# Will this change to a Trainium2 kernel pass its check?

The kernel runs 3 model parts in a row (switch, bloom560, glmedge) on the 8 cores of one Trainium2 chip. It is written with Tile and Bass and kept as a source tree under src/, which a build step joins into one file. The check builds it, runs it in the instruction-level simulator with the race detector on, and compares the outputs with a reference. The source before the change passes.

## The change

~~~diff
--- a/src/glmedge/mlp.py
+++ b/src/glmedge/mlp.py
@@ -50,8 +50,11 @@
                 act.wait(v, gate)
                 ticks.append(dve(v.tensor_tensor(hid[:, lo:hi], a.gate3[:, lo:hi], a.bank(5 + first // 4)[:, 0 : hi - lo], op=ALU.mult)))
     return ticks
-def down(k, hid):
+def down(k, hid, rounded):
     nc, a, pe = k.nc, k.a, k.pe
+    k.dve.wait(nc.tensor, rounded)
+    for n in range(2):
+        residual(k, n)
     for n, cols in enumerate(PIECES):
         out = a.bank(BANKS[n])[:, 0 : cols.stop - cols.start]
         for m in range(FT):
--- a/src/glmedge/sections.py
+++ b/src/glmedge/sections.py
@@ -6,7 +6,7 @@
 def feed(k):
     with section(
         k, "glm_mlp",
-        pe="ps w3g w3u x4n x4 hid3 wd3 ident",
+        pe="ps w3g w3u x4n x4 hid3 wd3 ident pick3 y1b_0 y1b_1",
         act="ps gate3 x4 zeros",
         dve="ps gate3 hid3",
     ):
@@ -17,13 +17,13 @@
         turned = mlp.turn(k)
         bloom_mlp.down(k, 0, 1, range(10, FT))
         bloom_mlp.round_own(k, 1, bloom_mlp.add_partial(k, 1))
+        rounded = k.dve.n
         finished(k, k.pe, "hid2", "pr_1", "wd2_2", "wd2_3")
-        mlp.down(k, mlp.gate_up(k, turned))
+        mlp.down(k, mlp.gate_up(k, turned), rounded)
 def finish(k):
     with section(k, "glm_sum", pe="ps same16 parts3_0 parts3_1 parts3_2 parts3_3 parts3_4 pick3 y1b_0 y1b_1", act="ps zeros", dve="ps"):
         touch(k, spare=6)
         for n in range(2):
-            mlp.residual(k, n)
             mlp.add_up(k, n)
         for n in range(2, 5):
             mlp.residual(k, n)
--- a/src/switch/attention.py
+++ b/src/switch/attention.py
@@ -12,7 +12,7 @@
         self.s, self.p, self.pt, self.nat, self.negm, self.rec, self.back = a.s1, a.p1, a.pt1, a.nat1, a.negm1, a.rec1, a.flip
         self.tokens, self.ones, self.ready = tokens, ones, ready
     def v(self, n):
-        self.v1[n] = qkv.values(self.k, n, qkv.project_v(self.k, n, self.tokens, range(4)), self.ones)
+        self.v1[n] = qkv.values(self.k, n, qkv.project_v(self.k, n, self.tokens, range(0 if n else 2, 4)), self.ones)
     def second_q(self):
         k = self.k
         tick = qkv.queries(k, 1, qkv.project(k, qkv.Q, 1, self.tokens), on_act=False)
--- a/src/switch/sections.py
+++ b/src/switch/sections.py
@@ -76,12 +76,13 @@
         for b in range(3):
             x.out(1, b)
         second_k = qkv.project(k, qkv.K, 1, x)
+        k.pool.wait(nc.tensor, got_w[qkv.V])
+        qkv.project_v(k, 0, x, range(2))
         k.pool.wait(nc.vector, first)
         own = qkv.own(k, 0, queries)
         keys.append(qkv.keys(k, 1, second_k, on_act=True))
         for ticket in got_b:
             nc.vector.wait_ge(*ticket)
-        k.pool.wait(nc.tensor, got_w[qkv.V])
         attention.Attention(k, x, ones, {0: [*keys, (k.dve, own)]}, late).run()
 def dispatch(k):
     a = k.a
~~~

## Review

The change touches src/glmedge/mlp.py. This read asks how residual, down and add_up use banks, start flags and waits before the change.

~~~text
$ cat -n src/glmedge/mlp.py | sed -n '1,80p'
1	from src.common.arena import BF
2	from src.common.columns import eight
3	from src.common.kernel import ACTF, ALU
4	from src.common.order import finished
5	from src.glmedge.config import FT, KT, PIECES
6	BANKS = (2, 7, 3, 4, 5)
7	class Fold:
8	    def __init__(self, k, w):
9	        self.k, self.w, self.ticks = k, w, {}
10	    def multiply(self, tiles=range(KT), on_dve=False):
11	        k, s, v, w = self.k, self.k.nc.scalar, self.k.nc.vector, self.w
12	        for t in tiles:
13	            x, g = w[:, 0, t, :], eight(k.a, "glmedge_g_m", t)
14	            self.ticks[t] = (k.dve, k.dve(v.tensor_scalar_mul(x, x, g))) if on_dve else (k.act, k.act(s.activation(x, x, ACTF.Copy, scale=g)))
15	    def add(self, tiles=range(KT), done=0):
16	        k, v, w = self.k, self.k.nc.vector, self.w
17	        for t in tiles:
18	            if t >= done:
19	                counter, tick = self.ticks[t]
20	                counter.wait(v, tick)
21	            last = v.scalar_tensor_tensor(w[:, 0, t, :], w[:, 1, t, :], eight(k.a, "glmedge_g_m", t, 1), w[:, 0, t, :], op0=ALU.mult, op1=ALU.add)
22	        k.dve(last)
23	def turn(k):
24	    nc, a, act = k.nc, k.a, k.act
25	    ticks = []
26	    for half, bank in enumerate((5, 6)):
27	        out = a.bank(bank, dtype=BF)[:, 0:512]
28	        for t in range(4):
29	            last = nc.tensor.transpose(out[:, 128 * t : 128 * t + 128], a.x4n[:, 4 * half + t :: KT], a.ident[:])
30	        k.pe.wait(nc.scalar, k.pe(last))
31	        ticks.append(act(nc.scalar.copy(a.x4[:, 4 * half : 4 * half + 4, :], out.rearrange("p (k r) -> p k r", k=4))))
32	    return ticks
33	def gate_up(k, turned):
34	    nc, a, pe, v, s, dve, act = k.nc, k.a, k.pe, k.nc.vector, k.nc.scalar, k.dve, k.act
35	    hid = a.hid3[:].rearrange("p m t -> p (m t)")
36	    ticks = []
37	    for i, w in enumerate((a.w3g, a.w3u)):
38	        for first, n in ((0, 4), (4, 2)):
39	            for m in range(first, first + n):
40	                out = a.bank(3 + 2 * i + first // 4)[:, 128 * (m % 4) : 128 * (m % 4) + 128]
41	                for t in range(KT):
42	                    act.wait(nc.tensor, turned[i or t // 4])
43	                    last = nc.tensor.matmul(out, w[:, 0, t, m::FT], a.x4[:, t, :], start=t == 0, stop=t == KT - 1)
44	            tick = pe(last)
45	            pe.wait(v if i else s, tick)
46	            lo, hi = 128 * first, 128 * (first + n)
47	            if i == 0:
48	                gate = act(s.activation(a.gate3[:, lo:hi], a.bank(3 + first // 4)[:, 0 : hi - lo], ACTF.Silu))
49	            else:
50	                act.wait(v, gate)
51	                ticks.append(dve(v.tensor_tensor(hid[:, lo:hi], a.gate3[:, lo:hi], a.bank(5 + first // 4)[:, 0 : hi - lo], op=ALU.mult)))
52	    return ticks
53	def down(k, hid):
54	    nc, a, pe = k.nc, k.a, k.pe
55	    for n, cols in enumerate(PIECES):
56	        out = a.bank(BANKS[n])[:, 0 : cols.stop - cols.start]
57	        for m in range(FT):
58	            k.dve.wait(nc.tensor, hid[m // 4])
59	            last = nc.tensor.matmul(out, a.hid3[:, m, :], a.wd3[:, m, cols], start=m == 0, stop=m == FT - 1)
60	        eng, c, copy = (nc.scalar, k.act, nc.scalar.copy) if n % 2 else (nc.vector, k.dve, nc.vector.tensor_copy)
61	        pe.wait(eng, pe(last))
62	        c(copy(getattr(a, f"part3_{n}")[:], out), by=2)
63	        finished(k, c, f"part3_{n}", before=1)
64	def rows(n):
65	    return slice(32 * (n // 2), 32 * (n // 2) + 16)
66	def pieces(k):
67	    return [(getattr(k.a, f"y2_{n}")[rows(n), :], cols) for n, cols in enumerate(PIECES)]
68	def total(k, n):
69	    return k.a.bank(n % 2)[rows(n), 0 : PIECES[n].stop - PIECES[n].start]
70	def residual(k, n):
71	    cols, y1b = slice(PIECES[n].start % 1024, (PIECES[n].stop - 1) % 1024 + 1), (k.a.y1b_0, k.a.y1b_1)
72	    k.nc.tensor.matmul(total(k, n), k.a.pick3[0:32, :], y1b[cols.start // 512][0:32, cols.start % 512 : (cols.stop - 1) % 512 + 1], start=True, stop=False)
73	def add_up(k, n):
74	    nc, a = k.nc, k.a
75	    tick = k.pe(nc.tensor.matmul(total(k, n), a.same16[:], getattr(a, f"parts3_{n}")[:], start=False, stop=True))
76	    eng, c, copy = (nc.scalar, k.act, nc.scalar.copy) if n % 2 else (nc.vector, k.dve, nc.vector.tensor_copy)
77	    k.pe.wait(eng, tick)
78	    c(copy(getattr(a, f"y2_{n}")[rows(n), :], total(k, n)), by=2)
79	    finished(k, c, f"y2_{n}", before=1)
~~~

The change touches src/glmedge/sections.py. This read asks which sections declare which tiles and in which order the work runs.

~~~text
$ cat -n src/glmedge/sections.py | sed -n '1,60p'
1	from src.bloom560 import mlp as bloom_mlp
2	from src.bloom560.config import FT
3	from src.common.order import finished, section
4	from src.common.warm import touch
5	from src.glmedge import mlp
6	def feed(k):
7	    with section(
8	        k, "glm_mlp",
9	        pe="ps w3g w3u x4n x4 hid3 wd3 ident",
10	        act="ps gate3 x4 zeros",
11	        dve="ps gate3 hid3",
12	    ):
13	        touch(k, act="y2_1 y2_3", dve="y2_0 y2_2 y2_4", spare=None)
14	        finished(k, k.act, "y2_1", "y2_3")
15	        finished(k, k.dve, "y2_0", "y2_2", "y2_4")
16	        k.nc.scalar.preload_act_table_set("silu_and_others")
17	        turned = mlp.turn(k)
18	        bloom_mlp.down(k, 0, 1, range(10, FT))
19	        bloom_mlp.round_own(k, 1, bloom_mlp.add_partial(k, 1))
20	        finished(k, k.pe, "hid2", "pr_1", "wd2_2", "wd2_3")
21	        mlp.down(k, mlp.gate_up(k, turned))
22	def finish(k):
23	    with section(k, "glm_sum", pe="ps same16 parts3_0 parts3_1 parts3_2 parts3_3 parts3_4 pick3 y1b_0 y1b_1", act="ps zeros", dve="ps"):
24	        touch(k, spare=6)
25	        for n in range(2):
26	            mlp.residual(k, n)
27	            mlp.add_up(k, n)
28	        for n in range(2, 5):
29	            mlp.residual(k, n)
30	        for n in range(2, 5):
31	            mlp.add_up(k, n)
~~~

The change touches src/switch/sections.py. This read asks what the attention section issues around the moved wait for the V weights.

~~~text
$ cat -n src/switch/sections.py | sed -n '1,80p'
1	from itertools import chain
2	from src.bloom560 import load as bloom_load
3	from src.bloom560 import prepare
4	from src.common import columns, constants
5	from src.common.norm import LN_EXP
6	from src.common.order import finished, section
7	from src.common.stream import landed, rest
8	from src.common.warm import touch, warm
9	from src.switch import attention, experts, front, load, outproj, qkv, route
10	def attend(k):
11	    nc, a = k.nc, k.a
12	    with section(
13	        k, "switch_attention",
14	        pe="ps ident zeros six x1all h1t w_raw qa1 qb1 k1 p1 pt1 v1 nat1 flip",
15	        act="ps x1all junk_s r1 colv h1t qf1 k1 v1 s1 negm1 p1 pt1 mix1b",
16	        dve="ps counti row16 colv x1all junk_v r1 h1t side k1 qf1 qa1 qb1 bias_a bias_b s1 negm1 pt1 rec1 nat1 mix1b",
17	        pool=constants.ALL + " w_raw six wext2 v1 got1a wo1",
18	    ):
19	        got_s = columns.load_sixes(k)
20	        nc.scalar.preload_act_table_set(LN_EXP)
21	        first = constants.begin(k)
22	        k.pool.wait(nc.tensor, first)
23	        warm(k, 3, 12)
24	        got_i = k.load_index()
25	        got_x = front.load_x(k, 0, 2) | front.load_x(k, 2, 2)
26	        got_w = qkv.load_w(k, qkv.K)
27	        got_x |= front.load_x(k, 4, 4)
28	        got_w |= qkv.load_w(k, qkv.Q, qkv.V)
29	        k.pid, k.pid_sp = k.find(nc.vector, got_i), k.find(nc.sync, got_i)
30	        k.half, k.half_sp = k.pid % 2, k.pid_sp % 2
31	        got_w = qkv.own_first(k, got_w, k.find(nc.gpsimd, got_i) % 2)
32	        x = front.Tokens(k, got_x)
33	        for i in range(4):
34	            x.square(i)
35	            if i % 2:
36	                x.rstd(i // 2)
37	        nc.tensor.wait_ge(*got_s)
38	        sixes = columns.turn_sixes(k, a.bank(1))
39	        for i in range(4):
40	            x.scale(i)
41	            if i % 2:
42	                x.turn(i // 2)
43	        gain = columns.copy_sixes(k, a.bank(1), sixes)
44	        warm(k, 3, 5)
45	        got_b = load.load_bias(k)
46	        load.load_out_projection(k)
47	        load.load_own_tokens(k)
48	        route.load_gates(k)
49	        load.load_expert(k, "gate")
50	        columns.load_rest(k)
51	        load.load_expert(k, "up")
52	        for engine in (nc.scalar, nc.vector):
53	            k.dve.wait(engine, gain)
54	        for b in (1, 0, 2):
55	            x.out(0, b)
56	        k.pool.wait(nc.tensor, got_w[qkv.K])
57	        first_k = qkv.project(k, qkv.K, 0, x)
58	        k.pool.wait(nc.tensor, got_w[qkv.Q])
59	        first_q = qkv.project(k, qkv.Q, 0, x)
60	        for i in range(4, 8):
61	            x.square(i)
62	        x.rstd(2)
63	        x.rstd(3)
64	        for i in range(4, 8):
65	            x.scale(i)
66	            if i % 2:
67	                x.turn(i // 2)
68	        k.dve.wait(nc.gpsimd, k.dve.n)
69	        ones = k.pool(nc.gpsimd.memset(a.v1[:, :, :, 64:65], 1.0))
70	        late = constants.build(k)
71	        k.pool.wait(nc.gpsimd, k.pool(nc.gpsimd.memset(a.got1a[:], 0.0)))
72	        k.pool.wait(nc.gpsimd, k.pool(nc.gpsimd.memset(a.wo1[64:128, 4:8, :], 0.0)))
73	        prepare.zero(k)
74	        keys = [qkv.keys(k, 0, first_k, on_act=True)]
75	        queries = qkv.queries(k, 0, first_q, on_act=True)
76	        for b in range(3):
77	            x.out(1, b)
78	        second_k = qkv.project(k, qkv.K, 1, x)
79	        k.pool.wait(nc.vector, first)
80	        own = qkv.own(k, 0, queries)
~~~

The change touches src/switch/attention.py. This read asks where the attention run makes the first call of v.

~~~text
$ cat -n src/switch/attention.py | sed -n '1,80p'
1	from src.common.order import finished
2	from src.common.softmax import Units, spread
3	from src.switch import qkv
4	class Attention(Units):
5	    units = [(0, i, 1024) for i in range(8)] + [(1, i, 1024) for i in range(4)]
6	    on_dve = (1, 3, 5, 7, 9)
7	    def __init__(self, k, tokens, ones, ready, late):
8	        super().__init__(k)
9	        self.late, self.v1 = late, {}
10	        a = k.a
11	        self.key, self.values = a.k1, a.v1
12	        self.s, self.p, self.pt, self.nat, self.negm, self.rec, self.back = a.s1, a.p1, a.pt1, a.nat1, a.negm1, a.rec1, a.flip
13	        self.tokens, self.ones, self.ready = tokens, ones, ready
14	    def v(self, n):
15	        self.v1[n] = qkv.values(self.k, n, qkv.project_v(self.k, n, self.tokens, range(4)), self.ones)
16	    def second_q(self):
17	        k = self.k
18	        tick = qkv.queries(k, 1, qkv.project(k, qkv.Q, 1, self.tokens), on_act=False)
19	        self.ready[4] = [(k.dve, qkv.own(k, 1, tick))]
20	    def shared_q(self):
21	        self.ready[8] = [(self.k.dve, qkv.shared(self.k))]
22	    def score(self, u):
23	        for counter, tick in self.ready.get(u, ()):
24	            counter.wait(self.k.nc.tensor, tick)
25	        super().score(u)
26	    def turn(self, u, *only):
27	        if u < 2:
28	            self.k.act.wait(self.k.nc.tensor, self.v1[u])
29	        super().turn(u, *only)
30	    def mix(self, u):
31	        if u == 0:
32	            self.k.act.wait(self.k.nc.tensor, self.v1[1])
33	        super().mix(u)
34	    def send(self, first, n, on_act=False):
35	        k = self.k
36	        k.pool.wait(k.nc.tensor, self.late)
37	        super().send(first, n, on_act)
38	        if first == 4:
39	            finished(k, k.act, "mix1a")
40	            finished(k, k.dve, "mix1a")
41	    def q(self, head, tile):
42	        return (self.k.a.qb1 if head else self.k.a.qa1)[:, 128 * tile : 128 * tile + 128]
43	    def bias(self, head, tile, n):
44	        table, at = (self.k.a.bias_b, 128 * (3 - tile)) if head else (self.k.a.bias_a, 128 * (7 - tile))
45	        return table[:, at : at + n]
46	    def weights(self, p, j):
47	        return p[:, 512 * (j // 4) + j % 4 : 512 * (j // 4) + 512 : 4]
48	    def sent(self, g, i, n, turned, on_act):
49	        a = self.k.a
50	        return spread(a.mix1a[0:64, :, 64 * g : 64 * g + 64] if g < 2 else a.mix1b[64:128, :, :], i, n, turned)
51	    def run(self):
52	        super().run({
53	            (1, "score"): lambda: self.v(0), (2, "score"): lambda: self.v(1), (3, "score"): self.second_q, (6, "mix"): self.shared_q,
54	        })
~~~

The reads showed the order of issue and that parts 0 and 1 of project_v(0) move before the attention run, while parts 2 and 3 stay in it. Open: which bank project_v uses and who else writes it. This read asks for the banks in src/switch/qkv.py.

~~~text
$ cat -n src/switch/qkv.py | sed -n '1,56p'
1	import concourse.bass as bass
2	from src.common.kernel import ACTF
3	from src.switch.config import KT
4	Q, K, V = range(3)
5	def natural(half):
6	    return half.rearrange("p (i t q) -> p t q i", i=4, q=32)
7	def tiles(half, back=False):
8	    x = half.rearrange("p (t u) -> p t u", t=4)
9	    return (x[:, :, ::-1] if back else x).rearrange("p t (q i) -> p t q i", i=4)
10	def load_w(k, *names):
11	    a, ins = k.a, k.ins
12	    return {m: k.stream.load(a.w_raw, a.w_raw[:, m, :, :], ins[f"switch_w_{'qkv'[m]}"][:, :].rearrange("(p k) c -> p k c", p=128)) for m in names}
13	def own_first(k, got, half):
14	    g, w, ticks = k.nc.gpsimd, k.a.w_raw, {}
15	    for m in (K, Q, V):
16	        g.wait_ge(*got[m])
17	        ticks[m] = k.pool(g.tensor_copy(w[:, m, :, 0:64], w[:, m, :, bass.ds(half * 128, 64)]))
18	    return ticks
19	def heads(k, m, t):
20	    return k.a.w_raw[:, m, t, 0:128]
21	def project(k, m, n, tokens):
22	    nc, a = k.nc, k.a
23	    for t in range(KT):
24	        tokens.wait(nc.tensor, "out", n, t)
25	        last = nc.tensor.matmul(a.bank({Q: 6, K: 2}[m] + n), heads(k, m, t), a.h1t[:, t, 512 * n : 512 * n + 512], start=t == 0, stop=t == KT - 1)
26	    return k.pe(last)
27	def keys(k, n, projected, on_act):
28	    nc, out, in_ = k.nc, tiles(k.a.k1[:, 512 * n : 512 * n + 512]), natural(k.a.bank(2 + n))
29	    eng, c, copy = (nc.scalar, k.act, nc.scalar.copy) if on_act else (nc.vector, k.dve, nc.vector.tensor_copy)
30	    k.pe.wait(eng, projected)
31	    return c, c(copy(out, in_))
32	def queries(k, n, projected, on_act):
33	    nc, out, in_ = k.nc, tiles(k.a.qf1[:, 512 * n : 512 * n + 512], back=True), natural(k.a.bank(6 + n))
34	    eng, c = (nc.scalar, k.act) if on_act else (nc.vector, k.dve)
35	    k.pe.wait(eng, projected)
36	    return c, c(eng.activation(out, in_, ACTF.Copy, scale=0.125) if on_act else eng.tensor_scalar_mul(out, in_, 0.125))
37	def own(k, n, ready):
38	    cols = slice(512 * n, 512 * n + 512)
39	    ready[0].wait(k.nc.vector, ready[1])
40	    return k.dve(k.nc.vector.tensor_scalar_mul(k.a.qa1[:, cols], k.a.qf1[:, cols], k.a.side[:, 0:1]))
41	def shared(k):
42	    return k.dve(k.nc.vector.tensor_scalar_mul(k.a.qb1[:], k.a.qf1[:, bass.ds(k.half * 512, 512)], k.a.side[:, 1:2]))
43	VALUES = (4, 5)
44	def project_v(k, n, tokens, parts):
45	    nc, a = k.nc, k.a
46	    for i in parts:
47	        at = 512 * n + 128 * i
48	        for t in range(KT):
49	            tokens.wait(nc.tensor, "out", n, t)
50	            last = nc.tensor.matmul(a.bank(VALUES[n])[:, 128 * i : 128 * i + 128], a.h1t[:, t, at : at + 128], heads(k, V, t), start=t == 0, stop=t == KT - 1)
51	    return k.pe(last)
52	def values(k, n, projected, ones):
53	    a, s = k.a, k.nc.scalar
54	    k.pe.wait(s, projected)
55	    k.pool.wait(s, ones)
56	    return k.act(s.copy(a.v1[:, 4 * n : 4 * n + 4, :, 0:64], a.bank(VALUES[n]).rearrange("p (i h c) -> p i h c", i=4, h=2)))
~~~

Units, the parent of Attention, was named in the import. This read asks which banks score, turn and mix use.

~~~text
$ cat -n src/common/softmax.py | sed -n '1,78p'
1	from src.common.arena import BF
2	from src.common.kernel import ACTF, ALU
3	from src.common.warm import warm
4	COLUMNS = (slice(0, 65), slice(65, 130))
5	def spread(half, i, n, turned):
6	    if n == 4:
7	        return [(half.rearrange("p s (b j) -> p b s j", b=2), turned.rearrange("p (b s j) -> p b s j", b=2, s=8))]
8	    pairs, at = [], 0
9	    while n:
10	        m, b, s = 2 - i % 2 if n > 1 else 1, i // 2, 4 * (i % 2)
11	        pairs.append((half[:, s : s + 4 * m, 32 * b : 32 * b + 32], turned[:, at : at + 128 * m].rearrange("p (s j) -> p s j", j=32)))
12	        i, n, at = i + m, n - m, at + 128 * m
13	    return pairs
14	class Units:
15	    key = values = s = p = pt = nat = negm = rec = back = None
16	    units = on_dve = ()
17	    fill = ()
18	    def __init__(self, k):
19	        self.k, self.t, self.last = k, {}, len(self.units) - 1
20	    def wait(self, engine, *key):
21	        counter, tick = self.t[key]
22	        counter.wait(engine, tick)
23	    def place(self, u):
24	        return self.units[u][1] % 4
25	    def mixed(self, u):
26	        return (6 + u // 4 % 2 if u < self.last else 7 - u // 4 % 2), self.place(u)
27	    def halves(self, u):
28	        n = self.units[u][2] // 128
29	        mid = (n + 1) // 2 if u == self.last else n
30	        return [(i, lo, hi, bank) for i, lo, hi, bank in ((0, 0, mid, 4 + u % 2), (1, mid, n, 0)) if lo < hi]
31	    def score(self, u):
32	        k, nc, (head, tile, n) = self.k, self.k.nc, self.units[u]
33	        if u >= 2:
34	            self.wait(nc.tensor, "max", u - 2)
35	        out = k.a.bank(2 * (u % 2), 2)
36	        if u in self.fill:
37	            warm(k, 2 * (u % 2), 1)
38	        for x in range(0, n, 512):
39	            last = nc.tensor.matmul(out[:, x : min(n, x + 512)], self.q(head, tile), self.key[:, x : min(n, x + 512)], start=True, stop=True)
40	        self.t["score", u] = k.pe, k.pe(last)
41	    def maximum(self, u):
42	        k, v, (head, tile, n) = self.k, self.k.nc.vector, self.units[u]
43	        self.wait(v, "score", u)
44	        if u >= 2:
45	            self.wait(v, "exp", u - 2, 0)
46	        self.t["max", u] = k.dve, k.dve(v.tensor_tensor_reduce(
47	            out=self.s[:, u % 2, 0:n], in0=k.a.bank(2 * (u % 2), 2)[:, 0:n], in1=self.bias(head, tile, n), scale=-1.0, scalar=3.0e38,
48	            op0=ALU.add, op1=ALU.min, accum_out=self.negm[:, u : u + 1],
49	        ))
50	    def exp(self, u):
51	        k, s = self.k, self.k.nc.scalar
52	        self.wait(s, "max", u)
53	        if u >= 2:
54	            self.wait(s, "turn", u - 2, 0)
55	        for i, lo, hi, _ in self.halves(u):
56	            x = slice(128 * lo, 128 * hi)
57	            self.t["exp", u, i] = k.act, k.act(s.activation(self.p[:, u % 2, x], self.s[:, u % 2, x], ACTF.Exp, bias=self.negm[:, u : u + 1], scale=-1.0))
58	    def turn(self, u, only=slice(None)):
59	        k, nc = self.k, self.k.nc
60	        for i, lo, hi, bank in self.halves(u)[only]:
61	            self.wait(nc.tensor, "exp", u, i)
62	            if u >= 2:
63	                self.wait(nc.tensor, *(("max", u - 1) if i else ("copy", u - 2, 0)))
64	            for j in range(lo, hi):
65	                last = nc.tensor.transpose(k.a.bank(bank, dtype=BF)[:, 128 * (j - lo) : 128 * (j - lo) + 128], self.weights(self.p[:, u % 2, :], j), k.a.ident[:])
66	            self.t["turn", u, i] = k.pe, k.pe(last)
67	    def copy(self, u):
68	        k, nc = self.k, self.k.nc
69	        on_dve = u in self.on_dve or u == self.last
70	        eng, c, copy = (nc.vector, k.dve, nc.vector.tensor_copy) if on_dve else (nc.scalar, k.act, nc.scalar.copy)
71	        for i, lo, hi, bank in self.halves(u):
72	            self.wait(eng, "turn", u, i)
73	            if u >= 2 and not i:
74	                self.wait(eng, "mix", u - 2)
75	            self.t["copy", u, i] = c, c(copy(self.pt[:, u % 2, 128 * lo : 128 * hi], k.a.bank(bank, dtype=BF)[:, 0 : 128 * (hi - lo)]))
76	    def mix(self, u):
77	        k, nc, (bank, place), taken = self.k, self.k.nc, self.mixed(u), COLUMNS[self.units[u][0]]
78	        if u % 4 == 0 and u >= 8:
~~~

Lines 32 to 77 of src/switch/sections.py use front.Tokens. This read asks which banks Tokens.turn and Tokens.out use and what they wait on.

~~~text
$ cat -n src/switch/front.py | sed -n '1,55p'
1	from src.common.arena import BF
2	from src.common.columns import six
3	from src.common.kernel import ACTF
4	from src.common.norm import mean_square
5	from src.switch.config import D, EPS, KT
6	TURNED = (0, 4, 5)
7	ON_ACT = (1, 3, 4, 5)
8	def load_x(k, first, n):
9	    half, i = first // 4, first % 4
10	    x = k.ins["switch_x"][512 * half : 512 * half + 512, :].rearrange("(p i) f -> p i f", i=4)
11	    return dict.fromkeys(range(first, first + n), k.stream.load(k.a.x1all, k.a.x1all[:, first : first + n, :], x[:, i : i + n, :]))
12	class Tokens:
13	    def __init__(self, k, got):
14	        self.k, self.got, self.ticks, self.squared = k, got, {}, {}
15	    def wait(self, engine, *key):
16	        counter, tick = self.ticks[key]
17	        counter.wait(engine, tick)
18	    def square(self, i):
19	        nc, a = self.k.nc, self.k.a
20	        eng, c, junk = (nc.scalar, self.k.act, a.junk_s) if i in ON_ACT else (nc.vector, self.k.dve, a.junk_v)
21	        eng.wait_ge(*self.got[i])
22	        if eng in self.squared:
23	            c.wait(eng, self.squared[eng])
24	        self.squared[eng] = c(mean_square(nc, eng, junk[:], a.x1all[:, i, :], D, a.r1[:, i : i + 1]))
25	        self.ticks["square", i] = c, self.squared[eng]
26	    def rstd(self, j):
27	        a, s, act = self.k.a, self.k.nc.scalar, self.k.act
28	        r = a.r1[:, 2 * j : 2 * j + 2]
29	        for i in (2 * j, 2 * j + 1):
30	            self.wait(s, "square", i)
31	        act.wait(s, act(s.activation(r, r, ACTF.Ln, bias=EPS)))
32	        self.ticks["rstd", j] = act, act(s.activation(r, r, ACTF.Exp, scale=-0.5))
33	    def scale(self, i):
34	        x, v = self.k.a.x1all[:, i, :], self.k.nc.vector
35	        self.wait(v, "rstd", i // 2)
36	        self.ticks["scale", i] = self.k.dve, self.k.dve(v.tensor_scalar_mul(x, x, self.k.a.r1[:, i : i + 1]))
37	    def turn(self, j):
38	        a, nc, n = self.k.a, self.k.nc, j // 2
39	        for i in (2 * j, 2 * j + 1):
40	            self.wait(nc.tensor, "scale", i)
41	        for c in range(KT):
42	            if j == 2:
43	                self.wait(nc.tensor, "out", 0, c | 1)
44	            for i in (2 * j, 2 * j + 1):
45	                at = 512 * (c % 2) + 128 * (i % 4)
46	                last = nc.tensor.transpose(a.bank(TURNED[c // 2], dtype=BF)[:, at : at + 128], a.x1all[:, i, c::KT], a.ident[:])
47	            if j % 2 and c % 2:
48	                self.ticks["turned", n, c // 2] = self.k.pe, self.k.pe(last)
49	    def out(self, n, b):
50	        a, nc = self.k.a, self.k.nc
51	        eng, counter = (nc.scalar, self.k.act) if b == 1 else (nc.vector, self.k.dve)
52	        self.wait(eng, "turned", n, b)
53	        for c in (2 * b, 2 * b + 1):
54	            out, in_, g = a.h1t[:, c, 512 * n : 512 * n + 512], a.bank(TURNED[b], dtype=BF)[:, 512 * (c % 2) :][:, 0:512], six(a, "switch_g_a", c)
55	            self.ticks["out", n, c] = counter, counter(eng.activation(out, in_, ACTF.Copy, scale=g) if b == 1 else eng.tensor_scalar_mul(out, in_, g))
~~~

The glm_mlp section calls bloom_mlp.down, add_partial and round_own. This read asks which banks and tiles those touch.

~~~text
$ cat -n src/bloom560/mlp.py | sed -n '1,62p'
1	from src.bloom560.config import FT, KT
2	from src.bloom560.outproj import HALVES
3	from src.common.columns import turned
4	from src.common.kernel import ACTF
5	from src.common.order import finished
6	BANKS = ((None, 2, 7, 3), (4, 5, 6, 3))
7	def up(k, side, ready=None):
8	    nc, a, pe, act, s = k.nc, k.a, k.pe, k.act, k.nc.scalar
9	    x, ticks = (a.h3t, a.h3p)[side], []
10	    for g, number in enumerate(BANKS[side]):
11	        first = number is None
12	        out = [a.bank(3 + m)[:, 0:128] if first else a.bank(number)[:, 128 * m : 128 * m + 128] for m in range(4)]
13	        if (side, g) == (0, 3):
14	            act.wait(nc.tensor, ticks[0])
15	        steps = [(m, t) for m in range(4) for t in range(KT)]
16	        for m, t in sorted(steps, key=lambda step: step[1]) if first else steps:
17	            if first:
18	                ready[t][0].wait(nc.tensor, ready[t][1])
19	            w = getattr(a, f"wu2_{t // 2}")
20	            last = nc.tensor.matmul(out[m], w[:, t % 2, 512 * g + m : 512 * g + 512 : 4], x[:, t, :], start=t == 0, stop=t == KT - 1)
21	        pe.wait(s, pe(last))
22	        for m in range(4):
23	            last = s.activation(a.hid2[:, FT * side + 4 * g + m, :], out[m], ACTF.Gelu_apprx_tanh, bias=turned(a, "bloom560_b_up", 4 * m + g))
24	        ticks.append(act(last))
25	    return ticks
26	def down(k, side, half, tiles, ticks=None, start=False, stop=False):
27	    nc, a, (lo, hi) = k.nc, k.a, HALVES[half]
28	    out = a.bank((2, 7)[half]) if side else a.ps[:, lo:hi]
29	    for m in tiles:
30	        if ticks:
31	            k.act.wait(nc.tensor, ticks[m // 4])
32	        w = getattr(a, f"wd2_{m // 4}")
33	        last = nc.tensor.matmul(out, a.hid2[:, FT * side + m, :], w[:, m % 4, lo:hi], start=start and m == 0, stop=stop and m == FT - 1, skip_group_check=not side)
34	    return k.pe(last)
35	def pick_rows(k, side, ticks=None):
36	    v, a, picked, cols = k.nc.vector, k.a, [], slice(16 * side, 16 * side + 16)
37	    for i, tick in enumerate(ticks or [0]):
38	        n = 4 if ticks else FT
39	        k.act.wait(v, tick)
40	        picked.append(k.dve(v.tensor_copy(a.hr2[:, n * i : n * i + n, cols], a.hid2[:, FT * side + n * i : FT * side + n * i + n, 1:32:2])))
41	    return picked
42	def rows_down(k, picked):
43	    nc, a, done = k.nc, k.a, []
44	    for half, (lo, hi) in enumerate(HALVES):
45	        for m in range(FT):
46	            k.dve.wait(nc.tensor, picked[m // 4])
47	            out, w = a.bank(4 + half)[32 * (m % 4) : 32 * (m % 4) + 32, :], getattr(a, f"wd2_{m // 4}")
48	            last = nc.tensor.matmul(out, a.hr2[:, m, :], w[:, m % 4, lo:hi], start=m < 4, stop=m >= FT - 4)
49	        done.append(k.pe(last))
50	    return done
51	def round_partial(k, half, tick):
52	    k.pe.wait(k.nc.vector, tick)
53	    k.dve(k.nc.vector.tensor_copy((k.a.pp_0, k.a.pp_1)[half][:], k.a.bank((2, 7)[half])), by=2)
54	    finished(k, k.dve, f"pp_{half}", before=1)
55	def round_own(k, half, tick):
56	    lo, hi = HALVES[half]
57	    k.pe.wait(k.nc.vector, tick)
58	    k.dve(k.nc.vector.tensor_copy((k.a.y1b_0, k.a.y1b_1)[half][:], k.a.ps[:, lo:hi]), by=2)
59	    finished(k, k.dve, f"y1b_{half}", before=1)
60	def add_partial(k, half):
61	    lo, hi = HALVES[half]
62	    return k.pe(k.nc.tensor.matmul(k.a.ps[:, lo:hi], k.a.ident[:], (k.a.pr_0, k.a.pr_1)[half][:], start=False, stop=True, skip_group_check=True))
~~~

The tiles y1b_0, y1b_1 and pick3 are now read earlier. This search asks for each line of src/ that names them.

~~~text
$ grep -rnE 'y1b|pick3|same16' src
src/bloom560/sections.py:35:        pool="pick3 sum3",
src/bloom560/mlp.py:58:    k.dve(k.nc.vector.tensor_copy((k.a.y1b_0, k.a.y1b_1)[half][:], k.a.ps[:, lo:hi]), by=2)
src/bloom560/mlp.py:59:    finished(k, k.dve, f"y1b_{half}", before=1)
src/bloom560/plan.py:18:    **stack(A0 + 38_944, ("y1b_0", [512], BF), ("y1b_1", [512], BF), ("brow2", [2, 1024], BF), end=A0 + 45_088),
src/schedule.py:11:    y0, y1 = Rows(k, [a.y0b], k.outs[0]), Rows(k, [a.y1b_0, a.y1b_1], k.outs[1])
src/common/constants.py:15:    ("same16", [16], BF),
src/common/constants.py:18:ALL = "side ident flip below blocks ones zeros count pos16 counti row16 same16 owner"
src/common/constants.py:53:    g.tensor_scalar(a.same16[:], a.count[:, 0:16], a.row16[:, 0:1], None, op0=ALU.is_equal)
src/glmedge/sections.py:23:    with section(k, "glm_sum", pe="ps same16 parts3_0 parts3_1 parts3_2 parts3_3 parts3_4 pick3 y1b_0 y1b_1", act="ps zeros", dve="ps"):
src/glmedge/mlp.py:71:    cols, y1b = slice(PIECES[n].start % 1024, (PIECES[n].stop - 1) % 1024 + 1), (k.a.y1b_0, k.a.y1b_1)
src/glmedge/mlp.py:72:    k.nc.tensor.matmul(total(k, n), k.a.pick3[0:32, :], y1b[cols.start // 512][0:32, cols.start % 512 : (cols.stop - 1) % 512 + 1], start=True, stop=False)
src/glmedge/mlp.py:75:    tick = k.pe(nc.tensor.matmul(total(k, n), a.same16[:], getattr(a, f"parts3_{n}")[:], start=False, stop=True))
src/glmedge/front.py:10:    g.memset(a.pick3[:], 0.0)
src/glmedge/front.py:12:    ramp(a.pick3[:], -2, -1)
src/glmedge/plan.py:14:    **stack(A0 + 48_160, ("pick3", [16], BF), ("sum3", [64], BF)),
~~~

The reads showed residual writes banks 0 and 1 in glm_mlp and add_up closes them in glm_sum. Hazards: other writers of banks 0 and 1 in between, and project_v bank 4. This read asks what touch and warm write.

~~~text
$ cat -n src/common/warm.py | sed -n '1,16p'
1	from src.common.kernel import ACTF
2	def warm(k, bank, n):
3	    out = k.a.bank(bank) if isinstance(bank, int) else bank
4	    for _ in range(n):
5	        k.nc.tensor.matmul(out, k.a.zeros[:, 0:128], k.a.zeros[:], start=True, stop=True)
6	def touch(k, pe="", act="", dve="", bank=7, spare=6):
7	    nc, column = k.nc, k.a.first_column
8	    for name in pe.split():
9	        nc.tensor.matmul(k.a.bank(bank)[0:1, 0:1], column(name), k.a.zeros[:, 0:1], start=True, stop=True)
10	    for names, eng, c, row in ((act, nc.scalar, k.act, 0), (dve, nc.vector, k.dve, 32)):
11	        cells = [column(name) for name in names.split()] + ([] if spare is None else [k.a.bank(spare)[row : row + 1, 0:1]])
12	        for cell in cells:
13	            rows = slice(0, 128) if cell.shape[0] == 128 else slice(row, row + 1)
14	            last = eng.activation(cell, k.a.zeros[rows, 0:1], ACTF.Copy) if eng is nc.scalar else eng.memset(cell, 0.0)
15	        c.wait(eng, c(last))
16	    return k.dve.n
~~~

The bloom code writes y1b_0. This read asks where its sections do so, and which lists name y1b_0.

~~~text
$ cat -n src/bloom560/sections.py | sed -n '75,122p'
75	def neighbour(k):
76	    nc, v = k.nc, k.nc.vector
77	    with section(
78	        k, "bloom_neighbour",
79	        pe="ps h3p hid2 hr2 wu2_0 wu2_1 wu2_2 wu2_3 wd2_0 wd2_1 wd2_2 wd2_3",
80	        act="colv w3u",
81	        dve="ps colv w3g",
82	    ):
83	        gate, up = glm_mlp.Fold(k, k.a.w3g), glm_mlp.Fold(k, k.a.w3u)
84	        gate.multiply(on_dve=True)
85	        gate.add()
86	        mlp.pick_rows(k, 0)
87	        gelu = mlp.up(k, 1)
88	        nc.scalar.preload_act_table_set(LN_EXP)
89	        sums = glm_front.sum_rows(k, mlp.rows_down(k, mlp.pick_rows(k, 1, gelu)), lambda: mlp.down(k, 1, 0, range(4), gelu, start=True))
90	        finished(k, k.act, "ps", "hid2", "cols", "part2", "pq3")
91	        finished(k, k.dve, "pq3")
92	        up.multiply(range(2))
93	        glm_front.add_kept(k, sums)
94	        finished(k, k.dve, "part2", "x3r", "hid2", "hr2")
95	        mlp.round_partial(k, 0, mlp.down(k, 1, 0, range(4, FT), stop=True))
96	        mlp.down(k, 1, 1, range(3), start=True)
97	def rows(k):
98	    with section(
99	        k, "bloom_rows",
100	        pe="ps hid2 wd2_0 wd2_1 wd2_2 wd2_3",
101	        act="zeros colv w3u r3 gate3 y1r",
102	        dve="colv w3u x3r prq3 y1r r3",
103	    ):
104	        up = glm_mlp.Fold(k, k.a.w3u)
105	        glm_front.normalize(k)
106	        finished(k, k.dve, "z4")
107	        up.multiply(range(2, 8))
108	        mlp.round_partial(k, 1, mlp.down(k, 1, 1, range(3, FT), stop=True))
109	        finished(k, k.dve, "ps")
110	        up.add(range(2), done=2)
111	        mlp.down(k, 0, 0, range(EARLY, FT))
112	def feed(k):
113	    with section(
114	        k, "bloom_mlp",
115	        pe="ps ident hid2 pr_0 wd2_0 wd2_1 wd2_2",
116	        dve="w3u colv",
117	    ):
118	        rest(k, "z4")
119	        mlp.round_own(k, 0, mlp.add_partial(k, 0))
120	        finished(k, k.dve, "ps")
121	        glm_mlp.Fold(k, k.a.w3u).add(range(2, 8), done=8)
122	        mlp.down(k, 0, 1, range(10))
~~~

This search asks which page in docs/ tells what start=True does.

~~~text
$ grep -rnE 'done=|done map|start=True|pending' docs
(library or docs, not printed)
~~~

The docs search pointed to 02-psum.md: start=True clears the has_written bits, not the data, of the bank that holds its output, in the 32-row quadrants the matmul writes. For matmuls without skip_group_check, the simulator's group check raises on a start=True where a group is still open in that bank and quadrant. Does the changed kernel pass?

## Verdict

1. The change issues residual 0 and 1 in glm_mlp instead of glm_sum, and half of project_v(0) before Attention.run.
2. y1b_1 and bank 1: round_own (bloom560/mlp.py 55-59) increments dve by 2. rounded is that value, and the tensor engine waits for it before the residuals. Both y1b tiles and pick3 join the pe list.
3. Bank 0: bloom_mlp rounds y1b_0 and finishes both tiles on dve, y1b_0 with before=1 and ps without it; in glm_mlp residual 0 accesses both, so its entry likely orders the residual.
4. Survival until add_up: turn uses banks 5 and 6, gate_up 3 to 6, down 2, 7, 3, 4, 5, touch 6. Residual 2 and 4 start in rows 32 and 64 of bank 0, residual 3 in row 32 of bank 1: separate quadrants, so neither bits nor the group check suffer.
5. Bank 4: Tokens.out(1,1) on scalar reads it. project(K,1) waits for "out",1,t of each t first, so the early project_v is ordered. Score uses banks 0 to 3; turn(0) follows v(0) and its wait. Parts 0,1 then 2,3 complete all columns, and values waits for the later pe tick.
6. Waits: got_w[V] comes from own_first, early on gpsimd, without tensor work; no cycle.
7. Open: prepare.zero's body and the exact done rules at entry were unread; both likely harmless. The heaviest risk, step 4, comes out clean.

Forecast: passes.

## The check

~~~text
tile_stack_switch_bloom560_glmedge.py: 40 modules, 1947 lines
Relative error of output 0 in the simulator: 4.141e-03
Relative error of output 1 in the simulator: 6.897e-03
Relative error of output 2 in the simulator: 7.866e-03
1 passed
~~~

## What the pass rests on

The changed kernel passed, with relative errors of at most 7.866e-03. The safety rests on the wait for rounded before the residuals in down. Does the race detector report a race when that line is taken away?

The wait for rounded orders the tensor engine behind round_own, where the vector engine reads bank 1 and writes y1b_1. residual 1 reads y1b_1 and overwrites rows 0 to 15 of bank 1. Before it in glm_mlp, the lines read make the tensor engine wait on act ticks in gate_up (line 42), and those come from copies in turn that wait on pe, so they carry no order from the vector engine. The hid waits follow the residuals. Without the wait the read and overwrite are unordered, although gate_up likely makes them late enough for right values.

~~~diff
--- a/src/glmedge/mlp.py
+++ b/src/glmedge/mlp.py
@@ -52,7 +52,6 @@
     return ticks
 def down(k, hid, rounded):
     nc, a, pe = k.nc, k.a, k.pe
-    k.dve.wait(nc.tensor, rounded)
     for n in range(2):
         residual(k, n)
     for n, cols in enumerate(PIECES):
~~~

Data race: the race detector should raise RaceCondition between round_own's tensor_copy on the vector engine and the residual 1 matmul on the tensor engine, over y1b_1 or over bank 1 of ps.

~~~text
tile_stack_switch_bloom560_glmedge.py: 40 modules, 1946 lines
E   concourse.bass_interp.WorkerRaceCondition: Worker process crashed during simulation: 1 (exit code 1), 2 (exit code 1), 3 (exit code 1), 4 (exit code 1), 5 (exit code 1), 6 (exit code 1), 7 (exit code 1), 8 (exit code 1)
E   Worker 1 raised bass_rust.RaceCondition: Single-core race (core 0)
E   READ(timed_kernel/y1b_1_219) without proper synchronization with prior op WRITE(timed_kernel/y1b_1_219) which is DVE instruction #281, but this READ is only synchronized with DVE instructions through #277.
E   Prior Instruction I-4591 : DVE TensorCopy out=[dt.bfloat16@timed_kernel/y1b_1_219_set:[[512, 128], [1, 512]]] in=[dt.float32@ps_set+512:[[4096, 128], [1, 512]]]  update:S[dve]+=2 layer=timed_kernel
E   Current Instruction I-4700 :  PE Matmult out=[dt.float32@ps_set+512:[[4096, 16], [1, 512]]] in=[dt.bfloat16@timed_kernel/y1b_1_219_set:[[512, 32], [1, 512]], dt.bfloat16@timed_kernel/pick3_262_set:[[16, 32], [1, 16]]] start_tensor_calc=True stop_tensor_calc=False tile_size=(32, 32) tile_position=(0, 0)  layer=timed_kernel
E   Prior WRITE AP: PhysicalAccessPattern(ap=[[512, 128], [1, 512]], offset=0, dtype=dt.bfloat16, dynamic_ap_info=None, memref='timed_kernel/y1b_1_219', memsetref='timed_kernel/y1b_1_219_set', shape_register=None, bass_ap=None)
E   Current READ AP: PhysicalAccessPattern(ap=[[512, 32], [1, 512]], offset=0, dtype=dt.bfloat16, dynamic_ap_info=None, memref='timed_kernel/y1b_1_219', memsetref='timed_kernel/y1b_1_219_set', shape_register=None, bass_ap=None)
E   Shadow view of prior WRITE:1884
E   Shadow view of current READ:1977
E   Prior Instruction Traceback:
E     File "test_sim_stack_switch_bloom560_glmedge.py", line 1161, in test_tile_stack_switch_bloom560_glmedge
E       _rtest()
E     File "test_sim_stack_switch_bloom560_glmedge.py", line 867, in test_tile_stack_switch_bloom560_glmedge
E       _ret = tile_stack_switch_bloom560_glmedge_kernel(tc, ins, outs)
E     File "src/main.py:32, in tile_stack_switch_bloom560_glmedge_kernel
E       schedule__run(k)
E     File "src/schedule.py:42, in schedule__run
E       glmedge_sections__feed(k)
E     File "src/glmedge/sections.py:19, in glmedge_sections__feed
E       bloom560_mlp__round_own(k, 1, bloom560_mlp__add_partial(k, 1))
E     File "src/bloom560/mlp.py:58, in bloom560_mlp__round_own
E       k.dve(k.nc.vector.tensor_copy((k.a.y1b_0, k.a.y1b_1)[half][:], k.a.ps[:, lo:hi]), by=2)
E   Current Instruction Traceback:
E     File "test_sim_stack_switch_bloom560_glmedge.py", line 1161, in test_tile_stack_switch_bloom560_glmedge
E       _rtest()
E     File "test_sim_stack_switch_bloom560_glmedge.py", line 867, in test_tile_stack_switch_bloom560_glmedge
E       _ret = tile_stack_switch_bloom560_glmedge_kernel(tc, ins, outs)
E     File "src/main.py:32, in tile_stack_switch_bloom560_glmedge_kernel
E       schedule__run(k)
E     File "src/schedule.py:42, in schedule__run
E       glmedge_sections__feed(k)
E     File "src/glmedge/sections.py:22, in glmedge_sections__feed
E       glmedge_mlp__down(k, glmedge_mlp__gate_up(k, turned), rounded)
E     File "src/glmedge/mlp.py:56, in glmedge_mlp__down
E       glmedge_mlp__residual(k, n)
E     File "src/glmedge/mlp.py:74, in glmedge_mlp__residual
E       k.nc.tensor.matmul(glmedge_mlp__total(k, n), k.a.pick3[0:32, :], y1b[cols.start // 512][0:32, cols.start % 512 : (cols.stop - 1) % 512 + 1], start=True, stop=False)
E   caused by RuntimeError: in instruction I-4700: OpDebugInfo(OpDebugInfoData { op_name: None, tensorizer_id: None, filename: Some("tile_stack_switch_bloom560_glmedge.py"), lineno: Some(1059), bass_funcname: Some("glmedge_mlp__residual"), kernel_name: Some("test_tile_stack_switch_bloom560_glmedge:timed_kernel"), 
E   (The other workers' errors are in this exception's `raised`, and on stderr.)
1 failed
~~~

## Why

In src/glmedge/mlp.py, down makes the tensor engine wait for the dve count rounded before residual 0 and 1. That count is taken in src/glmedge/sections.py right after round_own, whose tensor_copy reads bank 1 of ps and writes y1b_1. With the wait the check passed; with it removed, the run ended in a RaceCondition: residual 1's read of y1b_1 was synchronized with DVE instructions only through #277, while the copy was #281. The runs do not isolate the order on bank 0 or bank 1, the survival of the open sums until add_up, or the earlier project_v.

Here residual 1, which reads y1b_1, held in the later section glm_sum, and in glm_mlp, the section of the copy, behind a wait for the copy's dve count; in glm_mlp without that wait it raced.

Read before the verdict: src/glmedge/mlp.py:1-80, src/glmedge/sections.py:1-60, src/switch/sections.py:1-80, src/switch/attention.py:1-80, src/switch/qkv.py:1-56, src/common/softmax.py:1-78, src/switch/front.py:1-55, src/bloom560/mlp.py:1-62, src/common/warm.py:1-16, src/bloom560/sections.py:75-122.
